# Will this change to a Trainium2 kernel pass its check?

The kernel runs 3 model parts in a row (w2v, aftf, olmo1) on the 8 cores of one Trainium2 chip. It is written with Tile and Bass and kept as a source tree under src/, which a build step joins into one file. The check builds it, runs it in the instruction-level simulator with the race detector on, and compares the outputs with a reference. The source before the change passes.

## The change

~~~diff
--- a/src/aftf/plan.py
+++ b/src/aftf/plan.py
@@ -24,8 +24,8 @@
     **{f"h2_s{h}": (124 * KB + 512 + 512 * h, (128, 8, 32), BF16, 12, 14) for h in range(2)},
     **{f"h2_d{h}": ((127 + 4 * h) * KB, (128, 8, 256), BF16, 10, 14) for h in range(2)},
     **{f"hid2_{h}": ((155 + 2 * h) * KB, (128, 4, 256), BF16, 14, 14) for h in range(2)},
-    **{f"p2_{h}_s{j}": ((165 + 4 * h + 2 * j) * KB, (128, 8, 128), BF16, 14, 15) for h in range(2) for j in range(2)},
-    **{f"p2_{h}_d{j}": ((173 + 4 * h + 2 * j) * KB, (128, 8, 128), BF16, 10, 15) for h in range(2) for j in range(2)},
+    **{f"p2_{h}_s{j}": ((165 + 8 * h + 2 * j) * KB, (128, 8, 128), BF16, 14, 15) for h in range(2) for j in range(2)},
+    **{f"p2_{h}_d{j}": ((169 + 8 * h + 2 * j) * KB, (128, 8, 128), BF16, 10, 15) for h in range(2) for j in range(2)},
     "y2": (42 * KB, (64, 1024), BF16, 15, 17),
     "bo2": (199 * KB, (64, 1024), BF16, 5, 8),
     "bd2": (201 * KB, (64, 1024), BF16, 5, 15),
--- /dev/null
+++ b/src/common/warm.py
@@ -0,0 +1,9 @@
+from src.common.section import section
+def run(K, n):
+    with section(K, "warm") as s:
+        ident = K.A["ident"]
+        for _ in range(n):
+            step = K.nc.tensor.matmul(K.A.bank(7)[:, 0:128], lhsT=ident[:, :], rhs=ident[:, :], start=True, stop=True)
+        s.pe.tick(step)
+        s.last(s.pe, ident, K.A.pair[3])
+
--- a/src/olmo1/plan.py
+++ b/src/olmo1/plan.py
@@ -1,18 +1,18 @@
 from src.common.types import BF16, F32
 KB = 1024
 GATE_AT = (0, 46, 86, 26)
-DOWN_AT = (70, 78, 181, 143)
+DOWN_AT = (70, 78, 181, 165)
 PLAN = {
-    **{f"gate{i}": (GATE_AT[i] * KB, (128, 2, 8, 256), BF16, (2, 2, 12, 15)[i], 16) for i in range(4)},
-    **{f"upw{i}": (GATE_AT[i] * KB + 8 * KB, (128, 2, 8, 256), BF16, (2, 2, 12, 15)[i], 16) for i in range(4)},
-    **{f"dn{i}": (DOWN_AT[i] * KB, (128, 8, 2, 256), BF16, (13, 13, 14, 14)[i], 17) for i in range(4)},
+    **{f"gate{i}": (GATE_AT[i] * KB, (128, 2, 8, 256), BF16, (2, 2, 12, 15)[i], (15, 16, 16, 16)[i]) for i in range(4)},
+    **{f"upw{i}": (GATE_AT[i] * KB + 8 * KB, (128, 2, 8, 256), BF16, (2, 2, 12, 15)[i], (15, 16, 16, 16)[i]) for i in range(4)},
+    **{f"dn{i}": (DOWN_AT[i] * KB, (128, 8, 2, 256), BF16, (13, 13, 14, 16)[i], 17) for i in range(4)},
     "z3_s": (67 * KB, (128, 16, 32), BF16, 15, 16),
     "z3_d": (135 * KB, (128, 8, 512), BF16, 11, 16),
     "sel": (44 * KB, (32, 224), BF16, 14, 17),
     "sel_f": (45 * KB, (32, 224), F32, 14, 14),
     "res3": (20 * KB, (32, 8, 256), BF16, 16, 17),
     **{f"hid3_s{q}": ((62 + q) * KB, (128, 2, 256), BF16, 16, 17) for q in range(4)},
-    **{f"hid3_d{q}": ((102 + 8 * q) * KB, (128, 8, 512), BF16, 16, 17) for q in range(4)},
+    **{f"hid3_d{q}": ((127, 156, 0, 8)[q] * KB, (128, 8, 512), BF16, 16, 17) for q in range(4)},
     "sg0": (193 * KB, (128, 256), F32, 16, 16),
     "sg1": (194 * KB, (128, 256), F32, 16, 16),
     **{f"y3_{i}": (66 * KB + 512 * i, (128, 256), BF16, 17, 17) for i in range(2)},
--- a/src/schedule.py
+++ b/src/schedule.py
@@ -2,7 +2,7 @@
 from src.aftf import groups as aftf_groups
 from src.aftf import load as aftf_load
 from src.aftf import plan as aftf_plan
-from src.common import arena, consts, exchange, finish, mlp, project, stores
+from src.common import arena, consts, exchange, finish, mlp, project, stores, warm
 from src.common.context import Kernel
 from src.olmo1 import down, gateup
 from src.olmo1 import enter as olmo1_enter
@@ -51,12 +51,14 @@
         project.norm(K, A)
         project.columns(K, A)
         gather(K, "hA_d", "hA_s")
-        attend.steps(K, both, 4)
+        attend.steps(K, both, 5)
         mlp.run(K, A, range(4), loads=olmo1_load.gate_up(K, 0) + olmo1_load.gate_up(K, 1))
-        mlp.run(K, A, downs=range(4), beside=both)
+        mlp.run(K, A, downs=range(4))
         scatter(K, "pA_d0", "pA_s0")
-        mlp.run(K, A, downs=range(4, 8), beside=both)
-        scatter(K, "pA_d1", "pA_s1")
+        mlp.run(K, A, downs=range(4, 8))
+        pA = scatter(K, "pA_d1", "pA_s1", later=True)
+        attend.steps(K, both, 5)
+        pA()
         scatter(K, "mixB_d", "mixB_s")
         aftf_load.cast(K)
         olmo1_load.cast(K)
@@ -70,9 +72,9 @@
         project.columns(K, B)
         x1()
         gather(K, "hB_d", "hB_s")
+        warm.run(K, 40)
         mix.run(K, aftf_load.late(K))
         scatter(K, "mix2_d", "mix2_s")
-        stores.send_stripes(K, a["y0_root"], w2v.A.stripes, a["yA"])
         mlp.run(K, B, range(3))
         project.matmuls(K, P)
         project.norm(K, P)
@@ -80,8 +82,9 @@
         for p in (C, D):
             project.columns(K, p)
             gather(K, p.hd, p.h)
+        stores.send_stripes(K, a["y0_root"], w2v.A.stripes, a["yA"])
         mlp.run(K, B, downs=(0, 1, 2, 3))
-    with exchange.round_of(K, 7, "p2_0_d0", "p2_0_d1", "p2_1_d0", "p2_1_d1", "pB_d0", "pB_d1", "z3_d"):
+    with exchange.round_of(K, 3, "p2_0_d0", "p2_0_d1", "z3_d"):
         mlp.run(K, C, range(4), range(4), loads=olmo1_load.down(K, 0) + olmo1_load.down(K, 1))
         scatter(K, "p2_0_d0", "p2_0_s0")
         mlp.run(K, C, downs=range(4, 8))
@@ -95,20 +98,23 @@
         mlp.run(K, B, downs=(6, 7))
         mlp.run(K, D, downs=range(8))
         z3()
-        for name in ("pB_{}0", "pB_{}1", "p2_1_{}0", "p2_1_{}1"):
-            scatter(K, name.format("d"), name.format("s"))
+    with exchange.round_of(K, 7, "hid3_d0", "hid3_d1", "pB_d0", "pB_d1", "p2_1_d0", "p2_1_d1", "res3"):
         gateup.quarter(K, 0, olmo1_load.gate_up(K, 2) + olmo1_load.gate_up(K, 3))
-        gateup.quarter(K, 1)
+        gather(K, "hid3_d0", "hid3_s0")
+        scatter(K, "pB_d0", "pB_s0")
+        scatter(K, "pB_d1", "pB_s1")
+        gateup.quarter(K, 1, olmo1_load.down(K, 2) + olmo1_load.down(K, 3))
+        gather(K, "hid3_d1", "hid3_s1")
+        scatter(K, "p2_1_d0", "p2_1_s0")
+        scatter(K, "p2_1_d1", "p2_1_s1")
+        scatter(K, "res3", "y2c")
+        down.selector(K)
+    with exchange.round_of(K, 6, "hid3_d2", "hid3_d3", "y0_root", "y1_root", "y2_root0", "y2_root1"):
+        for q in (2, 3):
+            gateup.quarter(K, q)
+            gather(K, f"hid3_d{q}", f"hid3_s{q}")
         finish.run(K, B)
         finish.run(K, D)
-    with exchange.round_of(K, 9, "y0_root", "y1_root", "res3", "hid3_d0", "hid3_d1", "hid3_d2", "hid3_d3", "y2_root0", "y2_root1"):
-        scatter(K, "res3", "y2c")
-        down.selector(K)
-        load_(K, "olmo1_4", olmo1_load.down(K, 2) + olmo1_load.down(K, 3))
-        for q in range(4):
-            if q > 1:
-                gateup.quarter(K, q)
-            gather(K, f"hid3_d{q}", f"hid3_s{q}")
         stores.send_stripes(K, a["y0_root"], w2v.B.stripes, a["yB"])
         stores.send_stripes(K, a["y1_root"], ((0, 1), (256, 1)), a["y2"])
         stores.store(K, 0, a["y0_root"])
@@ -120,6 +126,6 @@
         stores.store(K, 2, a[f"y2_root{i}"], 128 * i)
 def gather(K, dst, src, later=False):
     return exchange.gather(K, K.A[dst][:, :, :], K.A[src][:, :, :], later)
-def scatter(K, dst, src):
-    exchange.scatter(K, K.A[dst][:, :, :], K.A[src][:, :, :])
+def scatter(K, dst, src, later=False):
+    return exchange.scatter(K, K.A[dst][:, :, :], K.A[src][:, :, :], later)
 
~~~

## Review

The change moves tiles in two plan files, adds a warm-up section and splits the exchange rounds in schedule.py. What does the unchanged schedule say about round order, sections and phases?

~~~text
$ cat -n src/schedule.py | sed -n '1,80p'
1	from src.aftf import enter, mix, near
2	from src.aftf import groups as aftf_groups
3	from src.aftf import load as aftf_load
4	from src.aftf import plan as aftf_plan
5	from src.common import arena, consts, exchange, finish, mlp, project, stores
6	from src.common.context import Kernel
7	from src.olmo1 import down, gateup
8	from src.olmo1 import enter as olmo1_enter
9	from src.olmo1 import load as olmo1_load
10	from src.olmo1 import plan as olmo1_plan
11	from src.w2v import attend, load, qkv
12	from src.w2v import enter as w2v_enter
13	from src.w2v import config as w2v
14	from src.w2v import plan as w2v_plan
15	from src.w2v.groups import GROUP
16	PLAN = {**consts.PLAN, **w2v_plan.PLAN, **aftf_plan.PLAN, **olmo1_plan.PLAN}
17	def run(tc, ins, outs):
18	    nc = tc.nc
19	    with nc.sbuf_tensor("arena", [128, arena.SIZE // 4], arena.F32) as slab:
20	        K = Kernel(tc, ins, outs, arena.Arena(nc, slab, PLAN))
21	        with tc.manual_schedule():
22	            stages(K)
23	def stages(K):
24	    a, load_ = K.A, K.stream.issue
25	    A, B, (C, D), P = GROUP["A"], GROUP["B"], aftf_groups.STRIPES, aftf_groups.PROJECT
26	    load_(K, "first", load.first(K))
27	    K.read_rank()
28	    load.norm_vectors(K)
29	    consts.make(K)
30	    load_(K, "heads", load.entered(K) + load.heads(K) + aftf_load.positions(K) + load.kept(K))
31	    load.other_vectors(K)
32	    with exchange.round_of(K, 6, "h0_1", "mixA_d", "mixB_d", "hA_d", "pA_d0", "pA_d1"):
33	        load.cast(K, 0, 16)
34	        w2v_enter.run(K)
35	        gather(K, "h0_1", "h0_s")
36	        load.biases(K)
37	        load.cast(K, 16, 39)
38	        near.weigh(K)
39	        qkv.run(K, 0)
40	        near.flip(K)
41	        load.residual(K)
42	        qkv.run(K, 1, load.second(K) + aftf_load.early(K))
43	        aftf_load.vectors(K)
44	        olmo1_load.vectors(K)
45	        aftf_load.biases(K)
46	        both = attend.Attend(K, (w2v.A, w2v.B))
47	        attend.steps(K, both, 12)
48	        scatter(K, "mixA_d", "mixA_s")
49	        attend.steps(K, both, 4)
50	        project.matmuls(K, A)
51	        project.norm(K, A)
52	        project.columns(K, A)
53	        gather(K, "hA_d", "hA_s")
54	        attend.steps(K, both, 4)
55	        mlp.run(K, A, range(4), loads=olmo1_load.gate_up(K, 0) + olmo1_load.gate_up(K, 1))
56	        mlp.run(K, A, downs=range(4), beside=both)
57	        scatter(K, "pA_d0", "pA_s0")
58	        mlp.run(K, A, downs=range(4, 8), beside=both)
59	        scatter(K, "pA_d1", "pA_s1")
60	        scatter(K, "mixB_d", "mixB_s")
61	        aftf_load.cast(K)
62	        olmo1_load.cast(K)
63	    with exchange.round_of(K, 6, "x1_d", "hB_d", "mix2_d", "h2_d0", "h2_d1", "y0_root"):
64	        finish.run(K, A, ("stg2", 0))
65	        enter.run(K, a["yA"])
66	        project.matmuls(K, B)
67	        project.columns(K, aftf_groups.ENTER)
68	        x1 = gather(K, "x1_d", "x1_s", later=True)
69	        project.norm(K, B)
70	        project.columns(K, B)
71	        x1()
72	        gather(K, "hB_d", "hB_s")
73	        mix.run(K, aftf_load.late(K))
74	        scatter(K, "mix2_d", "mix2_s")
75	        stores.send_stripes(K, a["y0_root"], w2v.A.stripes, a["yA"])
76	        mlp.run(K, B, range(3))
77	        project.matmuls(K, P)
78	        project.norm(K, P)
79	        mlp.run(K, B, (3,))
80	        for p in (C, D):
~~~

The schedule shows two rounds of six transfers and the attend steps 12, 4, 4 plus those run beside mlp. The earlier lines did not show how a section records its ticks and last accesses, which warm.py now uses. What do tick, last and the end of a section do in section.py?

~~~text
$ cat -n src/common/section.py | sed -n '1,40p'
1	from contextlib import contextmanager
2	ENGINES = ("tensor", "scalar", "vector", "gpsimd")
3	def whole(t):
4	    return t[tuple(slice(None) for _ in t.shape)]
5	class Clock:
6	    def __init__(self, section, engine, sem):
7	        self.section, self.engine, self.sem, self.n, self.seen = section, engine, sem, 0, {}
8	    def tick(self, step):
9	        step.then_inc(self.sem, 1)
10	        self.n += 1
11	        return self, self.n
12	    def wait(self, *marks):
13	        for clock, n in marks:
14	            if clock.section is self.section and self.seen.get(clock, 0) < n:
15	                self.seen[clock] = n
16	                self.engine.wait_ge(clock.sem, n)
17	class Section:
18	    def __init__(self, nc, sems, done):
19	        self.done, self.at_end, self.loads = done, {}, {}
20	        self.sp = Clock(self, nc.sync, None)
21	        self.clocks = [Clock(self, getattr(nc, e), sem) for e, sem in zip(ENGINES, sems)]
22	        self.pe, self.act, self.dve, self.pool = self.clocks
23	    def free(self, mark, *tensors):
24	        self.done.setdefault((mark[0].sem, mark[1]), []).extend(map(whole, tensors))
25	    def last(self, clock, *tensors):
26	        for t in tensors:
27	            self.at_end[clock, t.name] = t
28	    def close(self):
29	        for (clock, _), t in self.at_end.items():
30	            self.free((clock, clock.n), t)
31	        for c in self.clocks:
32	            if c.n:
33	                self.done.setdefault((c.sem, c.n), [])
34	@contextmanager
35	def section(K, name):
36	    done = {}
37	    with K.nc.named_scope(name), K.tc.tile_critical(name=name, done=done):
38	        s = Section(K.nc, K.sems, done)
39	        yield s
40	        s.close()
~~~

The earlier lines did not show how plan entries become memory. How does arena.py place tiles, order one tenant after another and map banks and pairs?

~~~text
$ cat -n src/common/arena.py | sed -n '1,28p'
1	from src.common.types import BF16, F32
2	SIZE = 207 * 1024
3	PAIRS = 4
4	def width(shape, dtype):
5	    n = 4 if dtype == F32 else 2
6	    for d in shape[1:]:
7	        n *= d
8	    return n
9	def check(plan):
10	    rows = [(o, o + width(s, t), a, b, n) for n, (o, s, t, a, b) in plan.items()]
11	    for i, (lo, hi, a, b, n) in enumerate(rows):
12	        assert hi <= SIZE and lo % 32 == 0, f"{n} ends at {hi}"
13	        for lo2, hi2, a2, b2, n2 in rows[:i]:
14	            assert hi <= lo2 or hi2 <= lo or b < a2 or b2 < a, f"{n} and {n2} share bytes in stages {max(a, a2)}..{min(b, b2)}"
15	class Arena:
16	    def __init__(self, nc, slab, plan):
17	        check(plan)
18	        base = nc.lookup_mloc(slab).addr
19	        self.t = {n: nc.alloc_sbuf_tensor_at(n, list(s), t, offset=base + o) for n, (o, s, t, _, _) in plan.items()}
20	        for name, shape in (("y0_root", [1280, 1024]), ("y1_root", [512, 1024]), ("y2_root0", [128, 2048]), ("y2_root1", [128, 2048])):
21	            self.t[name] = nc.dram_tensor(name, shape, BF16)
22	        self.pair = [nc.alloc_psum_tensor(f"pair{i}", [128, 2, 512], F32) for i in range(PAIRS)]
23	    def __getitem__(self, name):
24	        return self.t[name]
25	    def bank(self, i):
26	        return self.pair[i // 2][:, i % 2, :]
27	    def half(self, i):
28	        return self.pair[i // 2][:, i % 2, :].bitcast(BF16)
~~~

check in arena.py compares byte ranges and nominal stage ranges, and asserts size and alignment. What do gateup.quarter's sections and last accesses say about gate, upw, hid3 and sg tiles?

~~~text
$ cat -n src/olmo1/gateup.py | sed -n '1,24p'
1	from src.common.section import section
2	from src.common.types import ACTF, ALU
3	def quarter(K, q, loads=()):
4	    nc, a = K.nc, K.A
5	    z, hid = a["z3_d"], a[f"hid3_s{q}"]
6	    names = (f"gate{q}", f"upw{q}")
7	    with section(K, f"gateup{q}") as s:
8	        for j in range(2):
9	            ps, sg = a.pair[(2 * q + j) % 4], a[f"sg{j}"]
10	            for i, w in enumerate(names):
11	                for c in range(16):
12	                    lhsT = a[w][:, c // 8, c % 8, 128 * j : 128 * j + 128]
13	                    step = nc.tensor.matmul(ps[:, i, 0:256], lhsT=lhsT, rhs=z[:, :, 32 * c : 32 * c + 32], start=c == 0, stop=c == 15)
14	                full = s.pe.tick(step)
15	                if s.pe.n == 1:
16	                    K.stream.put(K, s, loads, full)
17	                if i == 0:
18	                    s.act.wait(full)
19	                    ready = s.act.tick(nc.scalar.activation(out=sg[:, :], in_=ps[:, 0, 0:256], func=ACTF.Silu))
20	            s.dve.wait(full, ready)
21	            done = s.dve.tick(nc.vector.tensor_tensor(out=hid[:, j, :], in0=sg[:, :], in1=ps[:, 1, 0:256], op=ALU.mult))
22	            s.free(done, a.pair[(2 * q + j) % 4], sg)
23	        s.last(s.pe, z, *(a[w] for w in names))
24	        s.last(s.dve, hid)
~~~

The earlier lines did not show the Attend class, whose steps the change regroups from 4 and beside to 5 and 5. How many steps has Attend, and which banks does it use?

~~~text
$ cat -n src/w2v/attend.py | sed -n '1,80p'
1	from src.common.section import section
2	from src.common.types import ACTF, ALU, AX
3	from src.w2v.config import BLOCK
4	def units(g, b):
5	    q0, n = g.spans[b]
6	    return [(g, b, e, q0 + 128 * i, 128 * i) for i in range(n // 128) for e in range(2)] + [(g, b, None, q0 + n - 64, n - 64)]
7	def pieces(g, b):
8	    q, end = g.spans[b][0], sum(g.spans[b])
9	    while q < end:
10	        stop = min(end, (q // 256 + 1) * 256)
11	        yield q - g.spans[b][0], q // 256, q % 256 // 32, (stop - q) // 32
12	        q = stop
13	class Attend:
14	    def __init__(self, K, groups):
15	        self.K, self.s, self.i = K, None, 0
16	        self.todo = [u for g in groups for b in range(2) for u in units(g, b)]
17	        self.exps, self.scaled, self.flipped, self.copied, self.mixed = [], [], [], [], []
18	    def into(self, s, flips):
19	        assert len(self.flipped) == len(self.copied) or self.flipped[-1][1] in flips, "transposes wait in a bank that is given up"
20	        self.s, self.flips = s, flips
21	    def ends(self, i):
22	        return 0 <= i < len(self.todo) and (i + 1 == len(self.todo) or self.todo[i + 1][:2] != self.todo[i][:2])
23	    def step(self):
24	        K, s, i, n = self.K, self.s, self.i, len(self.todo)
25	        if 0 <= i - 4 < n:
26	            self.copied.append(copy(K, s, self.todo[i - 4], i - 4, *self.flipped[i - 4]))
27	        if i < n:
28	            self.exps.append(weigh(K, s, self.todo[i], i, self.exps[-2:-1], [m for m, _ in self.flipped[i - 4 : i - 3]]))
29	        if 0 <= i - 3 < n:
30	            n_free = len(self.flips) - 1
31	            bank = self.flips[(i - 3) % len(self.flips)]
32	            self.flipped.append(flip(K, s, i - 3, bank, self.scaled[i - 3], self.copied[-1 - n_free : -n_free or None]))
33	        if 0 <= i - 1 < n:
34	            self.scaled.append(scale(K, s, i - 1, self.exps[i - 1]))
35	        if self.ends(i - 4):
36	            self.mixed.append(mix(K, s, *self.todo[i - 4][:2], self.copied[-2:], self.mixed[-1:]))
37	        self.i += 1
38	def weigh(K, s, unit, i, pair_free, p_free):
39	    nc, a = K.nc, K.A
40	    g, b, e, q0, _ = unit
41	    q, kT, pair, p, att = a["q" + g.name], a["kT"], a.pair[i % 2], a[f"p{i % 4}"], a["att1"]
42	    st = att[:, i, :]
43	    s.pe.wait(*pair_free)
44	    for half in range(2):
45	        c = BLOCK * b + 320 * half
46	        for e1 in (0, 1) if e is None else (e,):
47	            rows = slice(64 * e1, 64 * e1 + 64)
48	            out, cols = (pair[rows, half, 0:320], slice(q0, q0 + 64)) if e is None else (pair[:, half, 0:320], slice(q0, q0 + 128))
49	            step = nc.tensor.matmul(out, lhsT=q[rows, cols], rhs=kT[rows, c : c + 320], start=True, stop=True)
50	    s.dve.wait(s.pe.tick(step))
51	    top = s.dve.tick(nc.vector.tensor_reduce(out=st[:, 0:1], in_=pair[:, :, 0:320], axis=AX.XY, op=ALU.max, negate=True))
52	    s.act.wait(top, *p_free)
53	    out = p[:, :].rearrange("p (h c) -> p h c", h=2)
54	    s.last(s.pe, q, kT)
55	    s.last(s.act, pair, att, p)
56	    return s.act.tick(nc.scalar.activation(out=out, in_=pair[:, :, 0:320], func=ACTF.Exp, bias=st[:, 0:1], scale=1.0, accum_out=st[:, 1:2]))
57	def scale(K, s, i, ready):
58	    nc, p, att = K.nc, K.A[f"p{i % 4}"], K.A["att1"]
59	    st = att[:, i, :]
60	    s.dve.wait(ready)
61	    s.dve.wait(s.dve.tick(nc.vector.reciprocal(st[:, 2:3], st[:, 1:2])))
62	    s.last(s.dve, p, att)
63	    return s.dve.tick(nc.vector.tensor_scalar(out=p[:, :], in0=p[:, :], scalar1=st[:, 2:3], scalar2=None, op0=ALU.mult))
64	def flip(K, s, i, bank, ready, bank_free):
65	    nc, p, ps = K.nc, K.A[f"p{i % 4}"], K.A.half(bank)
66	    s.pe.wait(ready, *bank_free)
67	    for r in range(5):
68	        step = nc.tensor.transpose(ps[:, 128 * r : 128 * r + 128], p[:, 128 * r : 128 * r + 128], K.A["ident"][:, :])
69	    s.last(s.pe, p, K.A["ident"], K.A.pair[bank // 2])
70	    return s.pe.tick(step), bank
71	def copy(K, s, unit, i, ready, bank):
72	    nc, a = K.nc, K.A
73	    _, b, e, _, c = unit
74	    cols = a.half(bank)[:, 0:640].rearrange("p (r t) -> p r t", r=5)
75	    clock, put = (s.dve, nc.vector.tensor_copy) if i % 4 == 3 else (s.act, nc.scalar.copy)
76	    clock.wait(ready)
77	    for e1 in (0, 1) if e is None else (e,):
78	        pT, n = a[f"pT{2 * b + e1}"], 64 if e is None else 128
79	        step = put(pT[:, :, c : c + n], cols[:, :, 64 * e1 : 64 * e1 + 64] if e is None else cols)
80	        s.last(clock, pT, a.pair[bank // 2])
~~~

The earlier lines did not show what beside does in mlp.run. Which PSUM banks, tiles and sections does mlp.py use, and how does it step the attention beside itself?

~~~text
$ cat -n src/common/mlp.py | sed -n '1,58p'
1	from src.common.section import section
2	from src.common.types import ACTF
3	def chunks(T):
4	    n = 8 if 8 * T <= 512 else 4
5	    return [(r, n) for r in range(0, 8, n)]
6	class Banks:
7	    def __init__(self, K, s):
8	        self.K, self.s, self.i, self.emptied = K, s, 0, []
9	    def take(self, n):
10	        self.s.pe.wait(*self.emptied[-2:-1] if self.i > 1 else ())
11	        self.i += 1
12	        return self.K.A.bank(6 + (self.i - 1) % 2)[:, 0:n]
13	    def give(self, mark):
14	        self.emptied.append(mark)
15	        return mark
16	def up(K, s, p, banks, tiles):
17	    nc, a, T = K.nc, K.A, p.T
18	    h, w, hid = a[p.hd], a[p.wup], a[p.hid]
19	    for j in tiles:
20	        for r0, nr in chunks(T):
21	            ps = banks.take(nr * T)
22	            for k in range(8):
23	                cols = h[:, r0 : r0 + nr, T * k : T * k + T]
24	                mm = nc.tensor.matmul(ps, lhsT=w[:, k, 128 * j : 128 * j + 128], rhs=cols, start=k == 0, stop=k == 7)
25	            s.act.wait(s.pe.tick(mm))
26	            b, out = a[p.vec][:, p.bup + j : p.bup + j + 1], hid[:, j, r0 * T : r0 * T + nr * T]
27	            s.last(s.pe, h, w)
28	            s.last(s.act, hid, a[p.vec], a.pair[3])
29	            banks.give(s.act.tick(nc.scalar.activation(out=out, in_=ps, func=ACTF.Gelu_apprx_tanh, bias=b)))
30	            yield
31	def down(K, s, p, banks, tiles):
32	    nc, a, T = K.nc, K.A, p.T
33	    w, hid = a[p.wdn], a[p.hid]
34	    s.pe.wait(*banks.emptied[-1:])
35	    for j in tiles:
36	        for r0, nr in chunks(T):
37	            ps = banks.take(nr * T)
38	            for k in range(4):
39	                mm = nc.tensor.matmul(ps, lhsT=w[:, k, 128 * j : 128 * j + 128], rhs=hid[:, k, r0 * T : r0 * T + nr * T], start=k == 0, stop=k == 3)
40	            e, copy = ((s.dve, nc.vector.tensor_copy), (s.act, nc.scalar.copy))[banks.i % 2]
41	            e.wait(s.pe.tick(mm))
42	            out = a[f"{p.ps}{j // 4}"]
43	            s.last(s.pe, w, hid)
44	            s.last(e, out, a.pair[3])
45	            banks.give(e.tick(copy(out[:, r0 : r0 + nr, T * (j % 4) : T * (j % 4) + T], ps.rearrange("p (s t) -> p s t", t=T))))
46	            yield
47	def run(K, p, ups=(), downs=(), beside=None, loads=()):
48	    a = K.A
49	    with section(K, f"mlp_{p.hid}_{len(ups)}{len(downs)}") as s:
50	        banks = Banks(K, s)
51	        if beside:
52	            beside.into(s, (4,))
53	        for other, steps in ((None, up(K, s, p, banks, ups)), (beside, down(K, s, p, banks, downs))):
54	            for _ in steps:
55	                if banks.i == 1:
56	                    K.stream.put(K, s, loads, (s.pe, 1))
57	                if other:
58	                    other.step()
~~~

Hazards: (a) hid3_d2 and hid3_d3 lie on gate0 and upw0; (b) attention steps 26 for 28; (c) pair 3 in warm. What do steps and its flips require?

~~~text
$ cat -n src/w2v/attend.py | sed -n '80,100p'
80	        s.last(clock, pT, a.pair[bank // 2])
81	    return clock.tick(step)
82	def mix(K, s, g, b, ready, bank_free):
83	    nc, a, n = K.nc, K.A, g.spans[b][1]
84	    out, mixed = a.bank(5)[:, 0:n], a[f"mix{g.name}_s"]
85	    s.pe.wait(*ready, *bank_free)
86	    for r in range(5):
87	        for e in range(2):
88	            rows, pT = slice(64 * e, 64 * e + 64), a[f"pT{2 * b + e}"]
89	            step = nc.tensor.matmul(out[rows, :], lhsT=a["v"][:, 5 * b + r, rows], rhs=pT[:, r, 0:n], start=r == 0, stop=r == 4)
90	            s.last(s.pe, pT, a["v"])
91	    s.dve.wait(s.pe.tick(step))
92	    for c, h, s0, ns in pieces(g, b):
93	        step = nc.vector.tensor_copy(mixed[:, s0 : s0 + ns, 32 * h : 32 * h + 32], out[:, c : c + 32 * ns].rearrange("p (s i) -> p s i", i=32))
94	    s.last(s.dve, mixed, a.pair[2])
95	    return s.dve.tick(step)
96	def steps(K, attend, n):
97	    with section(K, f"attend{attend.i}") as s:
98	        attend.into(s, (4, 6))
99	        for _ in range(n):
100	            attend.step()
~~~

The lines of attend.py give each group's units from spans, which they did not show. Which spans do groups A and B have in w2v/config.py, so that the number of units and required steps can be counted?

~~~text
$ cat -n src/w2v/config.py | sed -n '1,22p'
1	from dataclasses import dataclass
2	from concourse import bass
3	D, HEADS, HD, HID = 1024, 16, 64, 4096
4	BLOCK, BLOCKS, TOKENS = 640, 2, 1280
5	EPS = 1e-5
6	@dataclass(frozen=True)
7	class Group:
8	    name: str
9	    stripes: tuple
10	    spans: tuple
11	    @property
12	    def tokens(self):
13	        return 256 * len(self.stripes)
14	    @property
15	    def mine(self):
16	        return 32 * len(self.stripes)
17	A = Group("A", ((1, 2), (513, 2)), ((0, 320), (320, 192)))
18	B = Group("B", ((0, 2), (512, 2), (1024, 1)), ((0, 320), (320, 448)))
19	def rows(ap, first, step, start, n):
20	    if step == 1:
21	        return ap[bass.ds(start + first, n), :]
22	    return ap.rearrange("(n two) d -> n two d", two=2)[bass.ds(start + first // 2, n), first % 2, :]
~~~

The source lines showed tile_critical as a library entry point. Which pages in docs/ treat collectives and tile_critical?

~~~text
$ grep -rnE 'block_collective|shared_outs|tile_critical|entry.barrier|wait_inc' docs
(library or docs, not printed)
~~~

Group spans give 8 + 12 = 20 units, needing 24 steps; 26 suffice, closing (b). But step 20 flips unit 17 into flips[17 % 2], bank 6, which mlp also takes: hazard (d). How does the simulator in bass_interp.py treat NaN?

~~~text
$ grep -rnE 'isnan|isfinite|require_finite|[Nn]a[Nn] (in|read)|stale|uninit|psum.*dtype|dtype.*psum' lib/concourse/bass_interp.py
(library or docs, not printed)
~~~

bass_interp.py line 5033 names require_finite with default true. The grep in docs pointed to 02-tile.md lines 118-140 for critical sections.

~~~text
$ cat -n docs/trainium-docs/programming-models/02-tile.md | sed -n '80,158p'
(library or docs, not printed)
~~~

Banks.take in mlp.py and the flips into bank 6 both use pair 3, with the copy in attend.py line 74 reading half(bank). Does src/w2v/groups.py give group A a T of 64, so that mlp writes 512 columns of bank 6?

~~~text
$ cat -n src/w2v/groups.py | sed -n '1,10p'
1	from types import SimpleNamespace
2	from src.w2v.config import A, B, EPS
3	from src.w2v.load import BM, BUP, GM
4	def names(g, banks):
5	    n = g.name
6	    return SimpleNamespace(
7	        T=g.mine, mix=f"mix{n}_d", w="wo1", x="x" + n, z="zg", h=f"h{n}_s", scratch="stg1", row="AB".index(n), vec="vec1", gain=GM, bias=BM, eps=EPS,
8	        after="bd1", banks=banks, hd=f"h{n}_d", wup="wup1", hid="hid" + n, bup=BUP, wdn="wdn1", ps=f"p{n}_s", pd=f"p{n}_d", y="y" + n, at=0,
9	    )
10	GROUP = {"A": names(A, (5, 7)), "B": names(B, (4, 5))}
~~~

Hazard (d) weighs most. Does the check stop on the non-finite values that bank 6, read as BF16, likely holds?

## Verdict

1. The change runs attention in steps 12, 4, 5, 5. config.py spans give 8 + 12 = 20 units; attend.py needs 20 + 4 = 24 steps, and 26 suffice.
2. The section of steps 16 to 20 uses flips (4, 6). Step 20 copies unit 16 (20 - 4), then flips unit 17 (20 - 3) into flips[17 % 2], bank 6. Before, step 19 ended with unit 16 in bank 4, and beside kept flips at (4,).
3. mlp.run(A) then follows. Banks.take in mlp.py line 12 alternates banks 6 and 7; T is 64, so each tile writes 512 F32 columns. Both kinds of section list pair 3 with last, but the transposes of unit 17 are overwritten and lost.
4. Step 21 copies unit 17 from half(6), 640 BF16 columns, which are 320 F32 columns of mlp sums. The assertion in into passes, since 6 is in (4, 6).
5. Low halves of F32 sums taken as BF16 have likely random exponents, about one in 256 all ones: NaN or inf enters pT2. bass_interp.py line 5033 gives require_finite the default true.
6. Closed: gate0 reads precede the round filling hid3_d2 and hid3_d3; warm writes bank 7 and lists pair 3.

Forecast: NaN or inf.

## The check

~~~text
tile_stack_w2v_aftf_olmo1.py: 36 modules, 1163 lines
E   concourse.bass_interp.WorkerFailure: Worker process crashed during simulation: 1 (exit code 1), 2 (exit code 1), 3 (exit code 1), 4 (exit code 1), 5 (exit code 1), 6 (exit code 1), 7 (exit code 1), 8 (exit code 1)
E   Worker 1 raised bass_rust.NonfiniteError: pair3 has 166 nan elements, 0.20263671875000003%
E   caused by RuntimeError: in instruction I-1331: OpDebugInfo(OpDebugInfoData { op_name: None, tensorizer_id: None, filename: Some("tile_stack_w2v_aftf_olmo1.py"), lineno: Some(822), bass_funcname: Some("w2v_attend__copy"), kernel_name: Some("test_tile_stack_w2v_aftf_olmo1:timed_kernel/attend21"), 
E   (The other workers' errors are in this exception's `raised`, and on stderr.)
1 failed
~~~

## Finding the cause

The check confirmed hazard (d): NonfiniteError on pair3 in w2v_attend__copy, scope attend21, 166 NaN elements. This run says nothing on hazard (a), which the verdict closed, nor on semaphore reuse across rounds. Does the check accept a first section of four steps, which ends with its pending transposes in bank 4?

The message names a copy in attend21 that reads 166 NaN elements from pair3. The change lengthened attend.steps before mlp.run(K, A) from 4 to 5, so that section covers steps 16 to 20. Step 20 copies unit 16 (20 - 4) and flips unit 17 (20 - 3) into flips[17 % 2] of (4, 6), which is bank 6. The three mlp.run(K, A) sections then write F32 results into banks 6 and 7 (mlp.py line 12). Step 21, in attend21, copies unit 17 from half(6) and reads halves of F32 sums as BF16. The assertion in into passes because 6 is in (4, 6). Four steps end with unit 16 (19 - 3) in flips[16 % 2], bank 4, outside mlp's banks.

~~~diff
--- a/src/schedule.py
+++ b/src/schedule.py
@@ -51,7 +51,7 @@
         project.norm(K, A)
         project.columns(K, A)
         gather(K, "hA_d", "hA_s")
-        attend.steps(K, both, 5)
+        attend.steps(K, both, 4)
         mlp.run(K, A, range(4), loads=olmo1_load.gate_up(K, 0) + olmo1_load.gate_up(K, 1))
         mlp.run(K, A, downs=range(4))
         scatter(K, "pA_d0", "pA_s0")
~~~

The NaN in pair3 should go away: unit 16 waits in bank 4, which the mlp sections leave alone, and 12 + 4 + 4 + 5 = 25 steps cover the 24 needed. The check likely passes.

~~~text
tile_stack_w2v_aftf_olmo1.py: 36 modules, 1163 lines
Relative error of output 0 in the simulator: 3.564e-03
Relative error of output 1 in the simulator: 4.761e-03
Relative error of output 2 in the simulator: 5.763e-03
1 passed
~~~

## Why

In src/schedule.py the change lengthened the attention section ahead of mlp.run(K, A) from four steps to five. The last step of that section, step 20, copied unit 16 and flipped unit 17 into bank 6, half of pair3. The three mlp sections that followed wrote F32 values into banks 6 and 7. Step 21, in attend21, then copied unit 17 from bank 6 as BF16, and worker 1 raised NonfiniteError there, on 166 NaN elements of pair3. The patch set that one count back to four, kept the rest of the change, and passed.

In these runs, a transpose left uncopied in bank 6 when mlp.run(K, A) began failed, while one left in bank 4 held, before the change and in the version that passed.

Read before the verdict: src/schedule.py:1-80, src/common/section.py:1-40, src/common/arena.py:1-28, src/olmo1/gateup.py:1-24, src/w2v/attend.py:1-80, src/common/mlp.py:1-58, src/w2v/attend.py:80-100, src/w2v/config.py:1-22, docs/trainium-docs/programming-models/02-tile.md:80-158, src/w2v/groups.py:1-10.
